# Will this change to a Trainium2 kernel pass its check?

The kernel runs 3 model parts in a row (loftr, wavlm, wan) on the 8 cores of one Trainium2 chip. It is written with Tile and Bass and kept as a source tree under src/, which a build step joins into one file. The check builds it, runs it in the instruction-level simulator with the race detector on, and compares the outputs with a reference. The source before the change passes.

## The change

~~~diff
--- a/src/schedule.py
+++ b/src/schedule.py
@@ -31,28 +31,28 @@
         attention.attend, opened("loftr.y"),
     ),
     "loftr.out": (
-        turn_vectors("second"), mlp.out_projection, load(*(f"loftr.w_mdown|{q}" for q in range(4)), "wavlm.w_q", "wavlm.w_k", "wavlm.w_v", "wavlm.w_o"),
+        turn_vectors("second"), mlp.out_projection, load(*(f"loftr.w_mdown|{q}" for q in range(4)), "wavlm.w_q", "wavlm.w_k", "wavlm.w_v"),
         batch("tables", "gpsimd", other_tables, wavlm_load.positions), fill(1.5),
     ),
     "loftr.up": (tables(GELU), mlp.up),
     "loftr.down": (
         mlp.down, tables(LOGS), mlp.rows, turn_vectors("later"), wavlm_load.gains, rope.tables,
-        load("wavlm.w_up", "wavlm.w_down", "wan.w_mod/a", "wan.w_ck"), batch("memory", "sync", wan_load.memory), fill(1.7),
+        load("wavlm.w_o", "wavlm.w_up", "wavlm.w_down", "wan.w_mod/a", "wan.w_ck"), fill(1.7),
     ),
     "wavlm.qkv": (wavlm_qkv.qkv,),
     "wavlm.attn": (
-        wavlm_attention.attend, load("wan.w_cv", "wan.w_k", "wan.w_q"),
+        wavlm_attention.attend, load("wan.w_cv"), batch("memory", "sync", wan_load.memory), load("wan.w_k"),
         opened("wavlm.h2"), wavlm_mlp.fold, fill(2.8),
     ),
     "wavlm.out": (wavlm_out.out_projection,),
     "wavlm.gather": (
         wavlm_out.gather_rows, arrived(*WAVLM_PIECES),
-        tables(GELU), mod.silu, memory.columns, wavlm_out.residual_rows, load("wan.w_mod:0/b", "wan.w_mod:1/b"),
+        tables(GELU), mod.silu, memory.columns, wavlm_out.residual_rows, load("wan.w_mod:0/b", "wan.w_q"),
         memory.keys, step(mod.modulation, "a"), step(mod.send, "a"), memory.key_sums, step(rope.send_stats, "cstat"), make_pairs,
     ),
     "wavlm.mlp": (wavlm_mlp.mlp, close, opened("wan.x"), tables(LOGS)),
     "wan.mod": (
-        wavlm_mlp.start_reduce, memory.values, load("wan.w_v", "wan.w_o|0"), memory.key_roots, fill(2.2),
+        wavlm_mlp.start_reduce, memory.values, load("wan.w_mod:1/b", "wan.w_v", "wan.w_o|0"), memory.key_roots, fill(2.2),
     ),
     "wan.memory": (),
     "wavlm.reduce": (step(wavlm_mlp.reduce, fold.gain_and_bias),),
@@ -87,11 +87,11 @@
     "wan.out": (wan_out.out_projection,),
     "wan.queries": (cross.queries,),
     "wan.cross": (cross.cross,),
-    "wan.crossout": (wan_out.cross_out,),
+    "wan.crossout": (mod.gate5, wan_mlp.bias_rows, wan_out.cross_out),
     "wan.gather": (
         wan_out.gather_rows, close, load("wan.w_down"),
         opened("wan.parts"), mlp.send_output, enter.send_output, tables(GELU),
-        mod.gate5, wan_mlp.bias_rows, fill(3),
+        wan_mlp.fold, fill(1.3),
     ),
     "wan.up": (wan_mlp.up, wan_mlp.residual),
     "wan.down": (arrived("loftr.y_all"), arrived("wavlm.y_all"), mlp.output, wavlm_mlp.output, wan_mlp.down),
--- a/src/wan/config.py
+++ b/src/wan/config.py
@@ -8,6 +8,7 @@
 EPS = 1e-6
 SCALE = 0.088388348
 SINGLE = (3, 9, 4, 10, 5, 11)
+H2 = ((0, 0, 1), (0, 1, 2), (0, 2, 3), (1, 0, 3))
 PIECES = tuple(f"wan.xT_{j}" for j in range(3))
 ALL = ("core_a", "core_b", "hbm")
 COLUMN_VECTORS = (
--- a/src/wan/load.py
+++ b/src/wan/load.py
@@ -1,17 +1,16 @@
 from src.common.own import own_heads
 from src.common.stream import Load
-from src.wavlm.config import PIECES as WAVLM_PIECES
 from src.wan.config import HTILE, N_ROWS, OWN_BIASES, PIECES, ROW_BIASES, SINGLE
 LOADS = [
     Load("wan.w_mod/a", share=(384, 0)), Load("wan.w_ck", own=256),
-    Load("wan.w_cv", own=256, gate="wavlm.mix"), Load("wan.w_k", own=256), Load("wan.w_q", own=256),
-    Load("wan.w_mod:0/b", share=(768, 3072), gate=WAVLM_PIECES[2]), Load("wan.w_mod:1/b", share=(768, 3072)),
-    Load("wan.w_v", own=256, gate="wavlm.parts + 3 us"), Load("wan.w_o|0", piece=256),
+    Load("wan.w_cv", own=256, gate="wavlm.mix"), Load("wan.w_k", own=256),
+    Load("wan.w_mod:0/b", share=(768, 3072), gate="wavlm.h2 + 3 us"), Load("wan.w_q", own=256),
+    Load("wan.w_mod:1/b", share=(768, 3072), gate="wavlm.parts + 3 us"), Load("wan.w_v", own=256), Load("wan.w_o|0", piece=256),
     Load("wan.w_o|1", gate="wan.xT + 3 us"), Load("wan.w_o|2", piece=256),
     Load("wan.w_o|3", gate="wan.stat_q"), Load("wan.w_cq|0"), Load("wan.w_cq|2", piece=256),
     Load("wan.w_cq#3", gate="wan.mix + 1 us"), *(Load(f"wan.w_cq#{f}") for f in SINGLE[1:]),
     Load("wan.w_co|0"), Load("wan.w_co|2"), *(Load(f"wan.w_co#{f}") for f in SINGLE),
-    *(Load(f"wan.w_up|{q}") for q in (0, 2, 1, 3)), Load("wan.w_down", rows=HTILE, gate="wan.h2b", piece=768),
+    *(Load(f"wan.w_up|{q}") for q in (0, 2, 1, 3)), Load("wan.w_down", rows=HTILE, gate="wan.h2_3", piece=768),
 ]
 def zeros(k):
     k.live["wan.rows"] = rows = k.sbuf("wan.rows")
--- a/src/wan/mlp.py
+++ b/src/wan/mlp.py
@@ -2,29 +2,51 @@
 from src.common.exchange import SWAP_ROWS, store
 from src.common.linear import accumulate, row_pick
 from src.common.pipe import Pipe, copy
-from src.common.types import ACT, ALU, PART
-from src.wan.config import D, HALF, HTILE, HTILES, N_ROWS, ROW_BIASES, TOKENS
+from src.common.types import ACT, ALU, BF16, PART
+from src.common.warm import WIDE
+from src.wan.config import D, H2, HALF, HTILE, HTILES, N_ROWS, ROW_BIASES, TILES, TOKENS
+from src.wan.mod import vector
 from src.wavlm.qkv import by_feature
+def fold(k):
+    nc, t, bias = k.nc, k.live, k.small("wan_fold_up", [128, TILES], BF16)
+    nc.vector.tensor_copy(bias[:], vector(k, 3))
+    ps = k.psum([HTILE, HTILES, WIDE])
+    for m in range(HTILES):
+        for f in range(TILES):
+            w = t[f"wan.w_up|{f // 3}"][:, f % 3, m * HTILE : (m + 1) * HTILE]
+            nc.tensor.matmul(ps[:, m, :], w, bias[:, f : f + 1].to_broadcast([128, WIDE]), start=f == 0, stop=f == TILES - 1)
+    for q in (0, 2, 1, 3):
+        t[f"wan.w_upf|{q}"] = out = k.sbuf(f"wan.w_upf|{q}")
+        for i in range(3):
+            w, gain = t[f"wan.w_up|{q}"][:, i, :], t["wan.gain4"][:, 3 * q + i : 3 * q + i + 1]
+            if q % 2:
+                nc.scalar.activation(out[:, i, :], w, ACT.Copy, scale=gain)
+            else:
+                nc.vector.tensor_scalar_mul(out[:, i, :], w, gain)
+    t["wan.b_up"] = out = k.small("wan_b_up", [HTILE, HTILES])
+    nc.vector.tensor_tensor(out[:], ps[:, :, 0], k.vectors["wan_b_up"][0:HTILE, :], ALU.add)
 def up(k):
     t = k.live
     t["wan.hid"] = hid = [k.sbuf("wan.hid") for _ in range(HTILES)]
-    w, bias = [t[f"wan.w_up|{q}"] for q in range(4)], k.vectors["wan_b_up"]
-    halves_in = [t["wan.h2a"], t["wan.h2b"]]
+    w, bias = [t[f"wan.w_upf|{q}"] for q in range(4)], t["wan.b_up"]
     banks = [k.psum([HTILE, 512], kind="five") for _ in range(HTILES)]
-    def pairs(c, m):
-        h2T = by_feature(halves_in[c], 6)
-        return [(w[2 * h + c][:, j, m * HTILE : (m + 1) * HTILE], h2T[:, 2 * j + h, :, :]) for j in range(3) for h in range(2)]
-    for m, ps in enumerate(banks):
-        accumulate(k.nc, ps[:], pairs(0, m), stop=False)
+    def pairs(n, m):
+        c, lo, hi = H2[n]
+        h2T = by_feature(t[f"wan.h2_{n}"], 2 * (hi - lo))
+        return [(w[2 * h + c][:, j, m * HTILE : (m + 1) * HTILE], h2T[:, 2 * (j - lo) + h, :, :]) for j in range(lo, hi) for h in range(2)]
+    last = len(H2) - 1
+    for n in range(last):
+        for m, ps in enumerate(banks):
+            accumulate(k.nc, ps[:], pairs(n, m), start=n == 0, stop=False)
     pe, _, act = k.pipe_semaphores()
     keys = {(act, m + 1): [hid[m], banks[m]] for m in range(HTILES)}
-    keys |= {(pe, HTILES): [w[1], w[3], halves_in[1]], (act, HTILES): [*keys[act, HTILES], k.vectors.tile("wan_b_up")]}
+    keys |= {(pe, HTILES): [w[1], w[3], t[f"wan.h2_{last}"]], (act, HTILES): [*keys[act, HTILES], bias]}
     with k.tc.tile_critical(name="wan_up", done=keys):
         for m, ps in enumerate(banks):
-            accumulate(k.nc, ps[:], pairs(1, m), start=False).then_inc(pe, 1)
+            accumulate(k.nc, ps[:], pairs(last, m), start=False).then_inc(pe, 1)
             k.nc.scalar.wait_ge(pe, m + 1)
             out = hid[m][0:HTILE, :]
-            k.nc.scalar.activation(out, ps[:], ACT.Gelu_apprx_tanh, bias=bias[0:HTILE, m : m + 1]).then_inc(act, 1)
+            k.nc.scalar.activation(out, ps[:], ACT.Gelu_apprx_tanh, bias=bias[:, m : m + 1]).then_inc(act, 1)
 def residual(k):
     nc, t = k.nc, k.live
     gate, x3, tmp = t["wan.gate5"], t["wan.x3"], k.sbuf("wan.last")
@@ -89,9 +111,8 @@
     d.residual()
     d.parts(jobs[0:11])
     d.rows(0)
-    d.parts(jobs[11:15])
+    d.parts(jobs[11:16])
     d.rows(1)
-    d.parts(jobs[15:16])
     d.rows(2)
     k.live["wan.down"] = d
 def reduce(k):
--- a/src/wan/out.py
+++ b/src/wan/out.py
@@ -2,9 +2,9 @@
 from src.common.exchange import SLOTS
 from src.common.linear import row_pick
 from src.common.norm import normalize
-from src.common.types import ACT, ALU
-from src.wan.mod import vector
-from src.wan.config import D, EPS, HALF, N_ROWS, ROW_BIASES, TILES, TOKENS
+from src.common.types import ALU
+from src.common.pipe import copy
+from src.wan.config import D, EPS, H2, HALF, N_ROWS, ROW_BIASES, TILES, TOKENS
 def slots():
     return [((c, j, h), 6 * h + 3 * c + j) for c in range(2) for j in range(3) for h in range(2)]
 def column(tile, slot):
@@ -66,19 +66,11 @@
     for c in range(2):
         normalize(k, x3n[:, chunk(c)], x3[:, chunk(c)], mean, rstd)
 def gather_rows(k):
-    nc, t, h2 = k.nc, k.live, k.sbuf("wan.h2")
-    gain, bias = t["wan.gain4"][:], vector(k, 3)
-    for c in range(2):
-        ps = halves.turn(k, t["wan.x3n"][:, chunk(c)], 3)
-        out = halves.by_half(h2[:, c, :].rearrange("p (j c) -> p j c", j=3))
-        if c == 0:
-            tmp = k.sbuf("wan.h2t")
-            nc.vector.tensor_tensor(tmp[:], halves.by_half(ps[:]), halves.spread(gain, 6, 3 * c, 3), ALU.mult)
-            nc.vector.tensor_tensor(out, tmp[:], halves.spread(bias, 6, 3 * c, 3), ALU.add)
-        else:
-            for j in range(3):
-                for h in range(2):
-                    f = 6 * h + 3 * c + j
-                    nc.scalar.activation(out[:, j, h, :], halves.by_half(ps[:])[:, j, h, :], ACT.Identity, bias=bias[:, f : f + 1], scale=gain[:, f : f + 1])
-        k.exchange.send("wan.h2" + "ab"[c], SLOTS, h2[:, c, :])
+    t, h2, ps = k.live, k.sbuf("wan.h2"), {}
+    for n, (c, lo, hi) in enumerate(H2):
+        if c not in ps:
+            ps[c] = halves.turn(k, t["wan.x3n"][:, chunk(c)], 3)
+        out = h2[:, c, lo * 128 : hi * 128]
+        copy(k.nc.scalar if c else k.nc.vector, out, ps[c][:, lo:hi, :].rearrange("p j c -> p (j c)"))
+        k.exchange.send(f"wan.h2_{n}", SLOTS, out)
 
--- a/src/wan/plan.py
+++ b/src/wan/plan.py
@@ -1,16 +1,16 @@
 from src.common.arena import Buf
 from src.common.types import BF16, F32
-from src.wan.config import D, HALF, HEADS, HIDDEN, HTILES, MEMORY, PIECES, SINGLE, TILES, TOKENS
+from src.wan.config import D, H2, HALF, HEADS, HIDDEN, HTILES, MEMORY, PIECES, SINGLE, TILES, TOKENS
 def quarters(name, width, *first_and_last):
     return [Buf(f"wan.w_{name}|{q}", (3, width), BF16, first, last) for q, (first, last) in enumerate(first_and_last)]
 WEIGHTS = [
     Buf("wan.w_mod:0/b", (6, 768), BF16, "wavlm.gather", "wan.values"),
-    Buf("wan.w_mod:1/b", (6, 768), BF16, "wavlm.gather", "wan.values"),
+    Buf("wan.w_mod:1/b", (6, 768), BF16, "wan.mod", "wan.values"),
     Buf("wan.w_mod/a", (TILES, 384), BF16, "loftr.down", "wavlm.gather"),
     Buf("wan.w_ck", (TILES, 256), BF16, "loftr.down", "wavlm.gather"),
     Buf("wan.w_cv", (TILES, 256), BF16, "wavlm.attn", "wan.mod"),
     Buf("wan.w_k", (TILES, 256), BF16, "wavlm.attn", "wan.values"),
-    Buf("wan.w_q", (TILES, 256), BF16, "wavlm.attn", "wan.values"),
+    Buf("wan.w_q", (TILES, 256), BF16, "wavlm.gather", "wan.values"),
     Buf("wan.w_v", (TILES, 256), BF16, "wan.mod", "wan.values"),
     *quarters("o", D, *[(first, "wan.out") for first in ("wan.mod", "wan.values", "wan.values", "wan.qk")]),
     *(Buf(f"wan.w_cq|{q}", (3, D), BF16, "wan.qk", "wan.queries") for q in (0, 2)),
@@ -27,7 +27,7 @@
     Buf("wan.twice", (4, 64, 2), BF16, "loftr.down", "loftr.down", bufs=2),
     Buf("wan.cosT", (512,), BF16, "loftr.down", "wan.rope"),
     Buf("wan.sinT", (512,), BF16, "loftr.down", "wan.rope"),
-    Buf("wan.mem", (2, D), BF16, "loftr.down", "wavlm.gather"),
+    Buf("wan.mem", (2, D), BF16, "wavlm.attn", "wavlm.gather"),
     Buf("wan.memT", (TILES, MEMORY), BF16, "wavlm.gather", "wan.mod"),
     Buf("wan.silu", (TILES,), BF16, "wavlm.attn", "wan.attn"),
     Buf("wan.mod_own/b", (6,), F32, "wan.values", "wan.queries"),
@@ -35,7 +35,7 @@
     Buf("wan.mod_own/a", (3,), F32, "wavlm.attn", "wan.mod"),
     Buf("wan.mod/a", (24,), F32, "wavlm.attn", "wan.reduce"),
     Buf("wan.gate2", (HALF,), F32, "wan.gates", "wan.out"),
-    Buf("wan.gate5", (D,), F32, "wan.gather", "wan.down"),
+    Buf("wan.gate5", (D,), F32, "wan.crossout", "wan.down"),
     Buf("wan.ck", (2, MEMORY), BF16, "wavlm.gather", "wan.crossout"),
     Buf("wan.cv", (2, 256), BF16, "wavlm.gather", "wan.crossout"),
     Buf("wan.csq", (2, MEMORY), BF16, "wavlm.gather", "wan.values"),
@@ -86,15 +86,14 @@
     Buf("wan.cmix", (2, 3, 128), BF16, "wan.cross", "wan.crossout"),
     Buf("wan.x3", (HALF,), F32, "wan.crossout", "wan.up"),
     Buf("wan.x3n", (HALF,), BF16, "wan.crossout", "wan.gather"),
-    Buf("wan.h2t", (3, 2, TOKENS), BF16, "wan.gather", "wan.gather", bufs=2),
     Buf("wan.h2", (2, 6 * TOKENS), BF16, "wan.gather", "wan.down"),
-    Buf("wan.h2a", (8, 6 * TOKENS), BF16, "wan.gates", "wan.up"),
-    Buf("wan.h2b", (8, 6 * TOKENS), BF16, "wan.gates", "wan.up"),
+    *(Buf(f"wan.h2_{n}", (8, (hi - lo) * 2 * TOKENS), BF16, "wan.gates", "wan.up") for n, (_, lo, hi) in enumerate(H2)),
+    *(Buf(f"wan.w_upf|{q}", (3, HIDDEN), BF16, "wan.gather", "wan.up") for q in range(4)),
     Buf("wan.hid", (512,), BF16, "wan.up", "wan.down", bufs=HTILES),
     *(Buf(f"wan.part_{tile}", (D,), BF16, "wan.down", "wan.end") for tile in range(4)),
     *(Buf(f"wan.parts_{tile}", (D,), BF16, "wan.gather", "wan.reduce") for tile in range(4)),
     Buf("wan.last", (HALF,), F32, "wan.up", "wan.up"),
-    Buf("wan.b_down", (HALF,), BF16, "wan.gather", "wan.up"),
+    Buf("wan.b_down", (HALF,), BF16, "wan.crossout", "wan.up"),
     Buf("wan.x3_high", (HALF,), BF16, "wan.up", "wan.down"),
     Buf("wan.x3_low", (HALF,), BF16, "wan.up", "wan.down"),
     Buf("wan.y", (HALF,), BF16, "wan.down", "wan.end", bufs=4),
@@ -103,7 +102,7 @@
 BUFS = [*WEIGHTS, *EARLY, *SELF, *CROSS]
 EXCHANGES = {
     "wan.x": (*PIECES, "wan.stat_k_all", "wan.stat_q_all", "wan.mod/b", "wan.cv_hbm", "wan.ck_hbm", "wan.mix_0", "wan.mix_1"),
-    "wan.h2": ("wan.h2a", "wan.h2b"),
+    "wan.h2": tuple(f"wan.h2_{n}" for n in range(len(H2))),
     "wan.parts": ("loftr.y_all", "wavlm.y_all", *(f"wan.parts_{tile}" for tile in range(4)), "wan.y_01", "wan.y_2", "wan.y_3"),
 }
 SHARED = {
--- a/src/wavlm/load.py
+++ b/src/wavlm/load.py
@@ -5,7 +5,7 @@
 from src.common.stream import Load
 from src.common.types import PART
 from src.wavlm.config import HALF, ROW_BIASES, ROW_GAINS, TOKENS
-LOADS = [Load(f"wavlm.w_{name}", own=128) for name in "qkv"] + [Load("wavlm.w_o"), Load("wavlm.w_up", gate="loftr.y"), Load("wavlm.w_down")]
+LOADS = [Load(f"wavlm.w_{name}", own=128) for name in "qkv"] + [Load("wavlm.w_o", gate="loftr.y + 3 us"), Load("wavlm.w_up"), Load("wavlm.w_down")]
 def zeros(k):
     for name, rows, engine in (("rows", 3, k.nc.gpsimd), ("gain_rows", PART, k.nc.vector), ("kp", PART, k.nc.vector)):
         k.live["wavlm." + name] = tile = k.sbuf("wavlm." + name)
@@ -24,7 +24,9 @@
         for h, p in HALVES:
             row = k.live["wavlm.gain_rows"][:, HALF * h : HALF * (h + 1)]
             k.nc.tensor.matmul(ps[p, :], row_pick(k, PART, i, TOKENS), row, start=True, stop=True)
-        k.nc.scalar.copy(gains[:, i, :], ps[:])
+        one = k.nc.scalar.copy(gains[:, i, :], ps[:])
+        if i == 2:
+            k.mark("loftr.y + 3 us", one)
 def positions(k, batch):
     k.live["wavlm.pos"] = pos = k.sbuf("wavlm.pos")
     bias = k.ins["wavlm_pos_bias"]
--- a/src/wavlm/out.py
+++ b/src/wavlm/out.py
@@ -21,5 +21,5 @@
     t, x1, tmp = k.live, k.sbuf("wavlm.x1"), k.sbuf("wavlm.z2")
     halves.scale_rows(k, x1[:], t["wavlm.z"][:], *t["wavlm.stats"], t["wavlm.gains"][:, 0, :], t["wavlm.gains"][:, 1, :], tmp[:])
     t["wavlm.x1_parts"] = parts = [k.sbuf("wavlm.x1_high"), k.sbuf("wavlm.x1_low")]
-    halves.two_parts(k, parts[0][:], parts[1][:], x1[:])
+    k.mark("wavlm.h2 + 3 us", halves.two_parts(k, parts[0][:], parts[1][:], x1[:]))
 
~~~

## Review

The change moves weight loads, gates and buffer lifetimes. Which steps and loads stand in src/schedule.py before the change, and in what order?

~~~text
$ cat -n src/schedule.py | sed -n '1,80p'
1	from concourse import mybir
2	from src.common import consts, halves, vectors, warm
3	from src.common.kernel import Kernel
4	from src.common.stages import STAGES
5	from src.common.steps import arrived, batch, close, fill, ident, load, make_pairs, opened, other_tables, step, tables, turn_vectors, vectors_of
6	from src.loftr import attention, load as loftr_load, mlp, plan as loftr_plan
7	from src.wan import attention as wan_attention, cross, enter, fold, load as wan_load, memory, mlp as wan_mlp, mod
8	from src.wan import out as wan_out, plan as wan_plan, qkv as wan_qkv, rope
9	from src.wavlm import attention as wavlm_attention, load as wavlm_load, mlp as wavlm_mlp, out as wavlm_out
10	from src.wavlm import plan as wavlm_plan, qkv as wavlm_qkv
11	from src.wan.config import SINGLE
12	from src.wavlm.config import PIECES as WAVLM_PIECES
13	PLAN = [*consts.BUFS, *halves.BUFS, *warm.BUFS, *vectors.BUFS, *loftr_plan.BUFS, *wavlm_plan.BUFS, *wan_plan.BUFS]
14	LOADS = [*loftr_load.LOADS, *wavlm_load.LOADS, *wan_load.LOADS]
15	EXCHANGES = {**loftr_plan.EXCHANGES, **wavlm_plan.EXCHANGES, **wan_plan.EXCHANGES}
16	SHARED = {**loftr_plan.SHARED, **wavlm_plan.SHARED, **wan_plan.SHARED}
17	ORDERED = {getattr(mybir.EngineType, e) for e in ("SP", "PE", "DVE", "Activation", "Pool")}
18	def singles(name):
19	    return [f"wan.w_{name}#{f}" for f in SINGLE]
20	LOGS, GELU = "natural_log_exp_and_others", "gelu_apprx_tanh_and_others"
21	WORK = {
22	    "start": (
23	        loftr_load.tokens, tables(LOGS), loftr_load.zeros, wavlm_load.zeros, wan_load.zeros,
24	        batch("ident", "scalar", ident), batch("first", "scalar", vectors_of("first")), loftr_load.last_tokens, batch("own", "gpsimd", vectors_of("own"), loftr_load.own),
25	        load("loftr.w_k", "loftr.w_q", "loftr.w_v"), batch("small", "sync", vectors_of("second"), loftr_load.small), load("loftr.w_o", "loftr.w_mup:0", "loftr.w_mup:1"), batch("rows", "gpsimd", loftr_load.rows),
26	        batch("later", "sync", vectors_of("later"), wavlm_load.small, wan_load.small, wan_load.angles),
27	        opened("loftr.mix"), fill(2.8),
28	    ),
29	    "loftr.qkv": (attention.heads,),
30	    "loftr.attn": (
31	        attention.attend, opened("loftr.y"),
32	    ),
33	    "loftr.out": (
34	        turn_vectors("second"), mlp.out_projection, load(*(f"loftr.w_mdown|{q}" for q in range(4)), "wavlm.w_q", "wavlm.w_k", "wavlm.w_v", "wavlm.w_o"),
35	        batch("tables", "gpsimd", other_tables, wavlm_load.positions), fill(1.5),
36	    ),
37	    "loftr.up": (tables(GELU), mlp.up),
38	    "loftr.down": (
39	        mlp.down, tables(LOGS), mlp.rows, turn_vectors("later"), wavlm_load.gains, rope.tables,
40	        load("wavlm.w_up", "wavlm.w_down", "wan.w_mod/a", "wan.w_ck"), batch("memory", "sync", wan_load.memory), fill(1.7),
41	    ),
42	    "wavlm.qkv": (wavlm_qkv.qkv,),
43	    "wavlm.attn": (
44	        wavlm_attention.attend, load("wan.w_cv", "wan.w_k", "wan.w_q"),
45	        opened("wavlm.h2"), wavlm_mlp.fold, fill(2.8),
46	    ),
47	    "wavlm.out": (wavlm_out.out_projection,),
48	    "wavlm.gather": (
49	        wavlm_out.gather_rows, arrived(*WAVLM_PIECES),
50	        tables(GELU), mod.silu, memory.columns, wavlm_out.residual_rows, load("wan.w_mod:0/b", "wan.w_mod:1/b"),
51	        memory.keys, step(mod.modulation, "a"), step(mod.send, "a"), memory.key_sums, step(rope.send_stats, "cstat"), make_pairs,
52	    ),
53	    "wavlm.mlp": (wavlm_mlp.mlp, close, opened("wan.x"), tables(LOGS)),
54	    "wan.mod": (
55	        wavlm_mlp.start_reduce, memory.values, load("wan.w_v", "wan.w_o|0"), memory.key_roots, fill(2.2),
56	    ),
57	    "wan.memory": (),
58	    "wavlm.reduce": (step(wavlm_mlp.reduce, fold.gain_and_bias),),
59	    "wavlm.end": (),
60	    "wan.x": (enter.enter,),
61	    "wan.values": (
62	        memory.scale_keys, step(fold.weights, "k"), step(fold.weights, "q"), load("wan.w_o|1", "wan.w_o|2"),
63	        fold.column_biases, step(mod.modulation, "b"), step(fold.late_weights, "v"), fill(1.3),
64	    ),
65	    "wan.qk": (
66	        wan_qkv.project, step(wan_qkv.squares, "k"), step(wan_qkv.squares, "q"), step(wan_qkv.columns, "k", 0, "dve"),
67	        step(wan_qkv.stats, "k"), step(rope.send_stats, "stat_k"), step(rope.products, "k", 0), step(wan_qkv.columns, "q", 0, "dve"),
68	        step(wan_qkv.stats, "q"), step(rope.send_stats, "stat_q"), step(mod.send, "b"), step(memory.send, "ck"), step(memory.send, "cv"),
69	        load("wan.w_o|3", "wan.w_cq|0", "wan.w_cq|2"), arrived("wan.stat_k_all", "wan.stat_q_all"), enter.residual,
70	        step(wan_qkv.columns, "k", 1, "act"), step(wan_qkv.columns, "q", 1, "act"),
71	        step(rope.turn, "k", 0), step(rope.products, "q", 0), step(rope.turn, "q", 0), step(rope.products, "k", 1),
72	    ),
73	    "wan.v": (
74	        step(rope.roots, "k"), step(rope.turn, "k", 1), step(rope.products, "q", 1), fill(0.65), rope.key_scale, step(rope.turn, "q", 1),
75	        step(rope.scale_key, 0), step(wan_qkv.values, (0,)),
76	    ),
77	    "wan.rope": (
78	        step(rope.roots, "q"), rope.query_scale, wan_attention.start, step(wan_qkv.values, (1,)),
79	        arrived("wan.ck_hbm"), step(memory.fetch, "ck"),
80	    ),
~~~

Lines 38 to 41 of src/schedule.py put wavlm_load.gains ahead of the loads of the loftr.down stage, and line 50 puts wavlm_out.residual_rows ahead of the load of wan.w_mod. How does src/common/stream.py bind gates, order queues and sequence loads?

~~~text
$ cat -n src/common/stream.py | sed -n '1,80p'
1	import re
2	from dataclasses import dataclass
3	from src.common.order import after
4	from src.common.own import own_heads, own_share
5	from src.common.types import PART
6	RING = 8
7	PIECE = 1536
8	@dataclass(frozen=True)
9	class Load:
10	    buf: str
11	    own: int = 0
12	    share: tuple = ()
13	    rows: int = PART
14	    gate: str = ""
15	    piece: int = PIECE
16	class Batch:
17	    def __init__(self, k, queue, name):
18	        self.k, self.queue, self.name, self.items, self.tiles = k, queue, name, [], []
19	    def add(self, tile, out, src):
20	        self.items.append((out, src))
21	        if not any(tile is t for t in self.tiles):
22	            self.tiles.append(tile)
23	    def issue(self, gate=""):
24	        k = self.k
25	        sem = k.tc.alloc_semaphore("batch_" + self.name)
26	        with k.tc.tile_critical(name="batch_" + self.name, done={(sem, 16 * len(self.items)): self.tiles}) as section:
27	            for out, src in self.items:
28	                self.queue.dma_start(out=out, in_=src).then_inc(sem, 16)
29	        if gate:
30	            after(k.tc, section, k.exchange.sent[gate], "the exchange has the DMA engines to itself")
31	class Stream:
32	    def __init__(self, k, loads):
33	        self.k, self.loads, self.count = k, {load.buf: load for load in loads}, 0
34	        self.ring = [k.tc.alloc_semaphore(f"stream{i}") for i in range(RING)]
35	    def issue(self, *names):
36	        for name in names:
37	            self._issue(self.loads.pop(name))
38	    def _issue(self, load):
39	        k = self.k
40	        sem, self.count = self.ring[self.count % RING], self.count + 1
41	        k.live[load.buf] = tile = k.sbuf(load.buf)
42	        name, kind, part = re.fullmatch(r"([^/:|#]+)([:|#]?)(\d*)(?:/.*)?", load.buf).groups()
43	        src = k.ins[name.replace(".", "_")].rearrange("(k p) n -> p k n", p=load.rows)
44	        if load.share:
45	            src = src[:, :, own_share(k.pid, *load.share)]
46	        if load.own:
47	            src = src[:, :, own_heads(k.pid, load.own)]
48	        if kind:
49	            n = src.shape[1] // {":": 2, "|": 4, "#": src.shape[1]}[kind]
50	            src = src[:, n * int(part) : n * (int(part) + 1), :]
51	        n = -(-src.shape[2] // load.piece)
52	        width = src.shape[2] // n
53	        with k.tc.tile_critical(name="load_" + re.sub(r"\W", "_", load.buf), done={(sem, 16 * n): [tile]}) as section:
54	            for lo in range(0, n * width, width):
55	                at = slice(lo, lo + width)
56	                k.nc.sync.dma_start(out=tile[0 : load.rows, :, at], in_=src[:, :, at]).then_inc(sem, 16)
57	        if load.gate:
58	            after(k.tc, section, k.exchange.sent[load.gate], "the exchange has the DMA engines to itself")
~~~

Stream issues loads on sync in call order with gates from exchange.sent. The change gives new first stages to five Buf entries of src/wan/plan.py. How does src/common/arena.py place a Buf, and can two placed buffers whose lifetimes meet share bytes?

~~~text
$ cat -n src/common/arena.py | sed -n '1,80p'
1	import re
2	from dataclasses import dataclass
3	from src.common.stages import at
4	from src.common.types import F32, PART
5	SBUF_BYTES = 209_000
6	BANK = 2048
7	@dataclass(frozen=True)
8	class Buf:
9	    name: str
10	    shape: tuple
11	    dtype: object
12	    first: str
13	    last: str
14	    bufs: int = 1
15	    rows: int = PART
16	    @property
17	    def bytes(self):
18	        n = 4 if self.dtype == F32 else 2
19	        for d in self.shape:
20	            n *= d
21	        return -(-n // 32) * 32
22	    def meets(self, other):
23	        return at(self.first) <= at(other.last) and at(other.first) <= at(self.last)
24	def place(bufs):
25	    placed = []
26	    for b in sorted(bufs, key=lambda b: (-b.bytes * b.bufs, b.name)):
27	        size, low = b.bytes * b.bufs, 0
28	        for start, end, _ in sorted((s, e, o.name) for s, e, o in placed if b.meets(o)):
29	            if start - low >= size:
30	                break
31	            low = max(low, end)
32	        placed.append((low, low + size, b))
33	    top = max(e for _, e, _ in placed)
34	    assert top <= SBUF_BYTES, f"the plan needs {top} bytes of a partition"
35	    return {b.name: s for s, _, b in placed}, top
36	class Live(dict):
37	    def __init__(self, bufs):
38	        super().__init__()
39	        self.bufs, self.stage = bufs, "start"
40	    def __getitem__(self, name):
41	        b = self.bufs.get(name)
42	        assert b is None or at(b.first) <= at(self.stage) <= at(b.last), f"{name} in {self.stage}: planned for {b.first} ... {b.last}"
43	        return super().__getitem__(name)
44	class Arena:
45	    def __init__(self, tc, pool, psum, bufs):
46	        self.tc, self.pool, self.banks = tc, pool, psum
47	        self.bufs = {b.name: b for b in bufs}
48	        assert len(self.bufs) == len(bufs), "two buffers of one name"
49	        self.offsets, self.top = place(bufs)
50	        self.live = Live(self.bufs)
51	    def sbuf(self, name, rows=None):
52	        b = self.bufs[name]
53	        assert at(b.first) <= at(self.live.stage) <= at(b.last), f"{name} taken in {self.live.stage}: planned for {b.first} ... {b.last}"
54	        shape = [rows or b.rows, *b.shape]
55	        return self.pool.tile(shape, b.dtype, name=re.sub(r"\W", "_", name), tag=name, bufs=b.bufs, offset=self.offsets[name])
56	    def psum(self, shape, dtype=F32, kind="one"):
57	        return self.banks.tile(shape, dtype, name="ps_" + kind, tag=kind, **KINDS[kind])
58	KINDS = {
59	    "one": dict(offset=0, bufs=7), "five": dict(offset=0, bufs=5), "sums": dict(offset=5 * BANK, bufs=2),
60	    "warm": dict(offset=7 * BANK, bufs=1),
61	}
~~~

Line 26 of src/common/arena.py packs by size and line 34 bounds the plan's top at 209000 bytes, and meets in line 23 keeps overlapping lifetimes apart. The change splits wan.h2 into four pieces. How does src/common/exchange.py allocate semaphores and tiles in open, count in send, and wait in close?

~~~text
$ cat -n src/common/exchange.py | sed -n '1,80p'
1	from src.common.types import BF16, CORES
2	GROUP = [list(range(CORES))]
3	class Exchange:
4	    def __init__(self, k, buffers, shared):
5	        self.k, self.buffers, self.shared = k, buffers, shared
6	        self.arrived = {}
7	        self.sent = {}
8	        self.open_name = None
9	    def open(self, name, stream=None):
10	        k = self.k
11	        for b in self.buffers[name]:
12	            k.live[b] = self._in_hbm(b) if b in self.shared else k.sbuf(b)
13	        outs = [self._all(b) for b in self.buffers[name]]
14	        self.open_name, self.block = name, k.tc.collective(replica_groups=GROUP, shared_outs=outs, sems=len(outs), stream=stream)
15	        self.cc = self.block.__enter__()
16	        self.incs = {b: (sem, 0) for b, sem in zip(self.buffers[name], self.cc.sems)}
17	    def _in_hbm(self, name):
18	        return self.k.nc.dram_tensor(name.replace(".", "_"), list(self.shared[name]), BF16, addr_space="Shared")
19	    def _all(self, name):
20	        return self.k.live[name][:, :] if name in self.shared else self.k.live[name][:]
21	    def send(self, buf, form, src, dst=None, **more):
22	        name = self.buffers[self.open_name][buf] if isinstance(buf, int) else buf
23	        dst, (sem, inc) = self.k.live[name][:] if dst is None else dst, self.incs[name]
24	        self.incs[name] = sem, inc + self.cc.remote_dma_broadcast_einops(dst, src, remote_sem=sem, **form, **more)
25	        self.sent[self.open_name] = self.sent[name] = self.cc.last_trigger
26	    def wait(self, *names):
27	        for name in names:
28	            wait = self.cc.wait_inc(*self.incs.pop(name), acquire=[self._all(name)])
29	            self.arrived.setdefault(self.open_name, wait)
30	            self.arrived[name] = wait
31	    def close(self):
32	        self.wait(*self.incs)
33	        self.block.__exit__(None, None, None)
34	        self.open_name = None
35	SLOTS = dict(repeat="R p c -> S p R c")
36	ROWS = dict(repeat="R (j t) c -> S (R j) t c")
37	TILE_MAJOR_ROWS = dict(repeat="R (t j) c -> S (R j) t c")
38	SWAP_COLUMNS = dict(rearrange="R p S c -> S p R c")
39	SWAP_ROWS = dict(rearrange="R (S j) c -> S (R j) c")
40	SWAP_TILE_ROWS = dict(rearrange="R (S j) t c -> S (R j) t c")
41	def by_token(rows, tiles):
42	    return rows[:, :].rearrange("(t m) c -> m t c", t=tiles)
43	def store(k, queue, out, rows):
44	    n = out.shape[1] // 2
45	    with k.tc.If(k.pids[queue] == 0):
46	        for at in (slice(0, n), slice(n, 2 * n)):
47	            queue.dma_start(out=out[:, at], in_=rows[:, at])
~~~

Lines 25 to 33 of src/common/exchange.py show sent and arrived keyed by piece names, with close waiting on every pending piece. The change moves gate5 and bias_rows before cross_out. In src/wan/mlp.py, what does bias_rows touch?

~~~text
$ cat -n src/wan/mlp.py | sed -n '1,80p'
1	from src.common import halves
2	from src.common.exchange import SWAP_ROWS, store
3	from src.common.linear import accumulate, row_pick
4	from src.common.pipe import Pipe, copy
5	from src.common.types import ACT, ALU, PART
6	from src.wan.config import D, HALF, HTILE, HTILES, N_ROWS, ROW_BIASES, TOKENS
7	from src.wavlm.qkv import by_feature
8	def up(k):
9	    t = k.live
10	    t["wan.hid"] = hid = [k.sbuf("wan.hid") for _ in range(HTILES)]
11	    w, bias = [t[f"wan.w_up|{q}"] for q in range(4)], k.vectors["wan_b_up"]
12	    halves_in = [t["wan.h2a"], t["wan.h2b"]]
13	    banks = [k.psum([HTILE, 512], kind="five") for _ in range(HTILES)]
14	    def pairs(c, m):
15	        h2T = by_feature(halves_in[c], 6)
16	        return [(w[2 * h + c][:, j, m * HTILE : (m + 1) * HTILE], h2T[:, 2 * j + h, :, :]) for j in range(3) for h in range(2)]
17	    for m, ps in enumerate(banks):
18	        accumulate(k.nc, ps[:], pairs(0, m), stop=False)
19	    pe, _, act = k.pipe_semaphores()
20	    keys = {(act, m + 1): [hid[m], banks[m]] for m in range(HTILES)}
21	    keys |= {(pe, HTILES): [w[1], w[3], halves_in[1]], (act, HTILES): [*keys[act, HTILES], k.vectors.tile("wan_b_up")]}
22	    with k.tc.tile_critical(name="wan_up", done=keys):
23	        for m, ps in enumerate(banks):
24	            accumulate(k.nc, ps[:], pairs(1, m), start=False).then_inc(pe, 1)
25	            k.nc.scalar.wait_ge(pe, m + 1)
26	            out = hid[m][0:HTILE, :]
27	            k.nc.scalar.activation(out, ps[:], ACT.Gelu_apprx_tanh, bias=bias[0:HTILE, m : m + 1]).then_inc(act, 1)
28	def residual(k):
29	    nc, t = k.nc, k.live
30	    gate, x3, tmp = t["wan.gate5"], t["wan.x3"], k.sbuf("wan.last")
31	    for h, p in halves.HALVES:
32	        at = slice(HALF * h, HALF * h + HALF)
33	        nc.vector.tensor_tensor(tmp[p, :], t["wan.b_down"][p, :], gate[p, at], ALU.mult)
34	    nc.vector.tensor_tensor(x3[:], x3[:], tmp[:], ALU.add)
35	    t["wan.x3_high"], t["wan.x3_low"] = high, low = k.sbuf("wan.x3_high"), k.sbuf("wan.x3_low")
36	    halves.two_parts(k, high[:], low[:], x3[:])
37	def bias_rows(k):
38	    rows, row = k.live["wan.rows"], ROW_BIASES.index("b_down")
39	    k.live["wan.b_down"] = out = k.sbuf("wan.b_down")
40	    for c in range(2):
41	        ps = k.psum([128, 384])
42	        pick = row_pick(k, N_ROWS, row, TOKENS)
43	        halves.bias(k, ps, pick, lambda h: rows[0:N_ROWS, HALF * h + 384 * c : HALF * h + 384 * c + 384], stop=True)
44	        k.nc.vector.tensor_copy(out[:, 384 * c : 384 * c + 384], ps[:])
45	class Down:
46	    def __init__(self, k):
47	        self.k, self.sums = k, [k.psum([128, 384], kind="sums") for _ in range(2)]
48	        self.rings = [[k.psum([128, 512], kind="five") for _ in range(n)] for n in (3, 2)]
49	        self.n = 0
50	    def residual(self):
51	        for c, ps in enumerate(self.sums):
52	            for name in ("high", "low"):
53	                x = self.k.live["wan.x3_" + name][:, 384 * c : 384 * c + 384]
54	                self.k.nc.tensor.matmul(ps[:], self.k.consts.ident, x, start=name == "high", stop=True, skip_group_check=True)
55	    def parts(self, jobs):
56	        k, t = self.k, self.k.live
57	        hid, w, pipe = t["wan.hid"], t["wan.w_down"], Pipe(k, f"wan_down{self.n}", self.rings[self.n % 2])
58	        self.n += 1
59	        pipe.touch("pe", *hid, w)
60	        pipe.touch("dve", t["wan.gate5"])
61	        for tile, n in jobs:
62	            part = t.get(f"wan.part_{tile}")
63	            if part is None:
64	                t[f"wan.part_{tile}"] = part = k.sbuf(f"wan.part_{tile}")
65	            out, lo = part[:, 384 * n : 384 * n + 384], 384 * n
66	            pairs = [(hid[m][0:HTILE, tile::4], w[0:HTILE, m, lo : lo + 384]) for m in range(HTILES)]
67	            gate = t["wan.gate5"][:, lo : lo + 384]
68	            pipe.job([128, 384], pairs, "dve", lambda e, ps, out=out, gate=gate: e.tensor_tensor(out, ps, gate, ALU.mult))
69	            if n == 3 or (tile, n) == jobs[-1]:
70	                pipe.finished(part)
71	        pipe.run(late=3 if self.n == 1 else 0)
72	        for tile, n in jobs:
73	            if n == 3:
74	                k.exchange.send(f"wan.parts_{tile}", SWAP_ROWS, t[f"wan.part_{tile}"][:], sizes=dict(j=16))
75	    def rows(self, tile):
76	        k, t, y = self.k, self.k.live, self.k.sbuf("wan.y")
77	        k.exchange.wait(f"wan.parts_{tile}")
78	        for c, ps in enumerate(self.sums):
79	            for h, p in halves.HALVES:
80	                part = t[f"wan.parts_{tile}"][:, HALF * h + 384 * c : HALF * h + 384 * c + 384]
~~~

What do two_parts, turn, by_half and bias in src/common/halves.py return, and on which engines do they act?

~~~text
$ cat -n src/common/halves.py | sed -n '1,80p'
1	from src.common.arena import Buf
2	from src.common.norm import inverse_root
3	from src.common.types import ACT, ALU, BF16
4	from src.common.warm import NS
5	BUFS = [Buf("halves.junk", (384,), BF16, "wavlm.out", "wan.crossout", bufs=2)]
6	ROWS = 64
7	HALVES = ((0, slice(0, 64)), (1, slice(64, 128)))
8	def bias(k, ps, pick, row, stop=False):
9	    for h, p in HALVES:
10	        k.nc.tensor.matmul(ps[p, :], pick, row(h), start=True, stop=stop)
11	def project(k, ps, lhs, rhs, stop=True):
12	    for i, left in enumerate(lhs):
13	        for h, p in HALVES:
14	            k.nc.tensor.matmul(ps[p, :], left, rhs(i, h), start=False, stop=stop and i == len(lhs) - 1)
15	def sums(k, name, n=1):
16	    return k.small(name + "_sums", [128, 2, n])
17	def add_squares(k, out, x, i=0):
18	    k.nc.scalar.activation(k.sbuf("halves.junk")[:, 0 : x.shape[1]], x, ACT.Square, accum_out=out[:, 1, i : i + 1])
19	def moments(k, x, name):
20	    raw, out = k.small(name + "_raw", [128, k.nc.vector.BN_STATS_DIM]), sums(k, name)
21	    k.nc.vector.bn_stats(raw[:], x)
22	    k.nc.vector.bn_aggr(out[:, :, 0], raw[:])
23	    k.nc.vector.scalar_tensor_tensor(out[:, 1, :], out[:, 0, :], out[:, 0, :], out[:, 1, :], op0=ALU.mult, op1=ALU.add)
24	    return out
25	def stats(k, total, pair, eps, name, meanwhile=lambda k: None):
26	    nc, ps, n = k.nc, k.psum([128, 2]), total.shape[2]
27	    for i in range(n):
28	        nc.tensor.matmul(ps[:], pair, total[:, :, i], start=i == 0, stop=i == n - 1)
29	    k.warm.fill(4 * NS)
30	    meanwhile(k)
31	    minus, rstd = k.small(name + "_minus", [128, 1]), k.small(name + "_rstd", [128, 1])
32	    nc.vector.tensor_scalar(minus[:], ps[:, 0:1], ps[:, 0:1], ps[:, 1:2], op0=ALU.mult, op1=ALU.subtract)
33	    inverse_root(k, rstd[:], minus[:], eps, scale=-1.0)
34	    return ps[:, 0:1], rstd[:]
35	def turn(k, rows, tiles):
36	    ps = k.psum([128, tiles, 128], BF16)
37	    for i in range(tiles):
38	        k.nc.tensor.transpose(ps[:, i, :], rows[:, i * 128 : (i + 1) * 128], k.consts.ident)
39	    return ps
40	def by_half(ap):
41	    return ap.rearrange("p j (h t) -> p j h t", h=2)
42	def spread(columns, tiles, lo=0, n=None):
43	    n = n or tiles
44	    view = columns.rearrange("p (h j) -> p j h", h=2)[:, lo : lo + n, :]
45	    return view.unsqueeze(3).to_broadcast([128, n, 2, ROWS])
46	def scale_rows(k, out, x, mean, rstd, gain, bias, tmp, total=None):
47	    k.nc.vector.scalar_tensor_tensor(tmp, x, mean, gain, op0=ALU.subtract, op1=ALU.mult)
48	    return k.nc.vector.scalar_tensor_tensor(out, tmp, rstd, bias, op0=ALU.mult, op1=ALU.add, accum_out=total)
49	def two_parts(k, high, low, x):
50	    k.nc.vector.tensor_copy(high, x)
51	    return k.nc.vector.tensor_tensor(low, x, high, ALU.subtract)
~~~

Lines 48 to 51 of src/common/halves.py show that two_parts returns its vector instruction, so the mark of residual_rows has an instruction to bind. What do gate5, gain and vector in src/wan/mod.py read?

~~~text
$ cat -n src/wan/mod.py | sed -n '1,75p'
1	from src.common.exchange import SLOTS
2	from src.common.halves import HALVES
3	from src.common.pipe import copy
4	from src.common.types import ACT, ALU, BF16, F32
5	from src.common.warm import WIDE
6	from src.wan.config import TILES, TOKENS
7	PARTS = {"a": (3, "wan_b_mod"), "b": (6, "wan_b_mod+")}
8	def silu(k):
9	    nc, cond = k.nc, k.vectors["wan_cond"]
10	    half, k.live["wan.silu"] = k.small("wan_half", [128, TILES]), k.sbuf("wan.silu")
11	    nc.scalar.activation(half[:], cond, ACT.Tanh, scale=0.5)
12	    nc.vector.tensor_scalar(half[:], half[:], 1.0, 0.5, op0=ALU.add, op1=ALU.mult)
13	    nc.vector.tensor_tensor(k.live["wan.silu"][:], half[:], cond, ALU.mult)
14	def modulation(k, part):
15	    nc, t, (tiles, bias) = k.nc, k.live, PARTS[part]
16	    w = [t["wan.w_mod/a"]] if part == "a" else [t[f"wan.w_mod:{n}/b"] for n in range(2)]
17	    x, ps, n = t["wan.silu"], k.psum([128, tiles, WIDE]), TILES // len(w)
18	    for m in range(tiles):
19	        for i in range(TILES):
20	            weights = w[i // n][:, i % n, m * 128 : (m + 1) * 128]
21	            nc.tensor.matmul(ps[:, m, :], weights, x[:, i : i + 1].to_broadcast([128, WIDE]), start=i == 0, stop=i == TILES - 1)
22	    t["wan.mod_own/" + part] = own = k.sbuf("wan.mod_own/" + part)
23	    nc.vector.tensor_tensor(own[:], ps[:, :, 0], k.vectors[bias], ALU.add)
24	def send(k, part):
25	    all_cores = k.live["wan.mod/" + part][:].rearrange("p (r m) -> p r m", r=8)
26	    k.exchange.send("wan.mod/" + part, SLOTS, k.live["wan.mod_own/" + part][:], all_cores)
27	def vector(k, i):
28	    part, at = ("a", i) if i < 2 else ("b", i - 2)
29	    return k.live["wan.mod/" + part][:, TILES * at : TILES * at + TILES]
30	def gain(k, i):
31	    k.live[f"wan.gain{i}"] = gain = k.scratch.tile([128, TILES], F32, name=f"wan_gain{i}", tag=f"wan_gain{i}", bufs=1)
32	    k.nc.vector.tensor_scalar_add(gain[:], vector(k, i), 1.0)
33	def _two_parts(k, i):
34	    high, low = k.small("wan_high", [128, TILES], BF16), k.small("wan_low", [128, TILES], BF16)
35	    k.nc.vector.tensor_copy(high[:], vector(k, i))
36	    k.nc.vector.tensor_tensor(low[:], vector(k, i), high[:], ALU.subtract)
37	    return high, low
38	def gate2(k):
39	    high, low = _two_parts(k, 2)
40	    k.live["wan.gate2"] = gate = k.sbuf("wan.gate2")
41	    for c in range(2):
42	        ps = k.psum([128, 3, 128])
43	        for n in range(3):
44	            for h, p in HALVES:
45	                f = 6 * h + 3 * c + n
46	                for part in (high, low):
47	                    lhs = part[:, f : f + 1].to_broadcast([128, TOKENS])
48	                    k.nc.tensor.matmul(ps[p, n, :], lhs, k.consts.ident, start=part is high, stop=part is low)
49	        one = k.nc.vector.tensor_copy(gate[:, 384 * c : 384 * c + 384], ps[:].rearrange("p n c -> p (n c)"))
50	        if c == 0:
51	            k.mark("wan.mix + 1 us", one)
52	def gate5(k):
53	    high, low = _two_parts(k, 5)
54	    k.live["wan.gate5"] = gate = k.sbuf("wan.gate5")
55	    for c in range(4):
56	        ps = k.psum([128, 3, 128])
57	        for n in range(3):
58	            for part in (high, low):
59	                lhs = part[:, 3 * c + n : 3 * c + n + 1].to_broadcast([128, 128])
60	                k.nc.tensor.matmul(ps[:, n, :], lhs, k.consts.ident, start=part is high, stop=part is low)
61	        copy(k.nc.scalar if c % 2 else k.nc.vector, gate[:, 384 * c : 384 * c + 384], ps[:].rearrange("p n c -> p (n c)"))
~~~

Lines 52 to 61 of src/wan/mod.py show that gate5 takes four banks of kind one, and lines 40 to 41 of src/wan/mlp.py show that bias_rows takes two more. Hazards so far: bank slots held over from wan.cross, plan top, gate cycles, lost lifetimes. Does cross_out in src/wan/out.py use banks or tiles begun earlier?

~~~text
$ cat -n src/wan/out.py | sed -n '1,80p'
1	from src.common import halves
2	from src.common.exchange import SLOTS
3	from src.common.linear import row_pick
4	from src.common.norm import normalize
5	from src.common.types import ACT, ALU
6	from src.wan.mod import vector
7	from src.wan.config import D, EPS, HALF, N_ROWS, ROW_BIASES, TILES, TOKENS
8	def slots():
9	    return [((c, j, h), 6 * h + 3 * c + j) for c in range(2) for j in range(3) for h in range(2)]
10	def column(tile, slot):
11	    c, j, h = slot
12	    return tile[:, c, j, 64 * h : 64 * h + 64]
13	class Project:
14	    def __init__(self, k, name):
15	        self.k, self.name, self.row = k, "wan.w_" + name, ROW_BIASES.index("b_" + name)
16	        self.ps, rows = [k.psum([128, 384]), k.psum([128, 384])], k.live["wan.rows"]
17	        for c, ps in enumerate(self.ps):
18	            halves.bias(k, ps, row_pick(k, N_ROWS, self.row, TOKENS), lambda h: rows[0:N_ROWS, self.at(c)[h]])
19	    def at(self, c):
20	        return [slice(HALF * h + 384 * c, HALF * h + 384 * c + 384) for h in range(2)]
21	    def weights(self, f, columns):
22	        single = self.k.live.get(f"{self.name}#{f}")
23	        return self.k.live[f"{self.name}|{f // 3}"][:, f % 3, columns] if single is None else single[:, 0, columns]
24	    def add(self, c, lhs, last=True):
25	        halves.project(self.k, self.ps[c], [x for _, x in lhs], lambda i, h: self.weights(lhs[i][0], self.at(c)[h]), stop=last)
26	        return self.ps[c]
27	    def finish(self, lhs, emit):
28	        for one in lhs[:-2]:
29	            for c in range(2):
30	                self.add(c, [one], last=False)
31	        for c in range(2):
32	            emit(c, self.add(c, lhs[-2:]))
33	def chunk(c):
34	    return slice(384 * c, 384 * c + 384)
35	def heads_of(k, h):
36	    return [(2 * r + h, k.live[f"wan.mix_{h}"][:, r, :]) for r in range(TILES // 2)]
37	def first_heads(k):
38	    k.live["wan.project"] = project = Project(k, "o")
39	    for c in range(2):
40	        project.add(c, heads_of(k, 0), last=False)
41	def out_projection(k):
42	    nc, t = k.nc, k.live
43	    t["wan.x2"], t["wan.x2b"] = x2, x2b = k.sbuf("wan.x2"), k.sbuf("wan.x2b")
44	    project, lhs = t["wan.project"], heads_of(k, 1)
45	    for c in range(2):
46	        at, ps = chunk(c), project.add(c, lhs)
47	        nc.vector.tensor_tensor(x2[:, at], ps[:], t["wan.gate2"][:, at], ALU.mult)
48	        nc.vector.tensor_tensor(x2b[:, at], x2[:, at], t["wan.res"][:, at], ALU.add)
49	def out_residual(k):
50	    for c in range(2):
51	        x2 = k.live["wan.x2"][:, chunk(c)]
52	        k.nc.vector.tensor_tensor(x2, x2, k.live["wan.res"][:, chunk(c)], ALU.add)
53	def cross_out(k):
54	    nc, t = k.nc, k.live
55	    t["wan.x3"], t["wan.x3n"] = x3, x3n = k.sbuf("wan.x3"), k.sbuf("wan.x3n")
56	    total = halves.sums(k, "wan_ln2", 2)
57	    lhs = [[(f, column(t["wan.cmix"], slot)) for slot, f in slots() if slot[0] == step] for step in range(2)]
58	    def residual(c, ps):
59	        x = x3[:, chunk(c)]
60	        nc.vector.scalar_tensor_tensor(x, ps[:], 1.0, t["wan.x2"][:, chunk(c)], op0=ALU.mult, op1=ALU.add, accum_out=total[:, 0, c : c + 1])
61	        halves.add_squares(k, total, x, c)
62	    for c in range(2):
63	        t["wan.project"].add(c, lhs[0], last=False)
64	    t["wan.project"].finish(lhs[1], residual)
65	    mean, rstd = halves.stats(k, total, k.consts.pairs[D], EPS, "wan_ln2")
66	    for c in range(2):
67	        normalize(k, x3n[:, chunk(c)], x3[:, chunk(c)], mean, rstd)
68	def gather_rows(k):
69	    nc, t, h2 = k.nc, k.live, k.sbuf("wan.h2")
70	    gain, bias = t["wan.gain4"][:], vector(k, 3)
71	    for c in range(2):
72	        ps = halves.turn(k, t["wan.x3n"][:, chunk(c)], 3)
73	        out = halves.by_half(h2[:, c, :].rearrange("p (j c) -> p j c", j=3))
74	        if c == 0:
75	            tmp = k.sbuf("wan.h2t")
76	            nc.vector.tensor_tensor(tmp[:], halves.by_half(ps[:]), halves.spread(gain, 6, 3 * c, 3), ALU.mult)
77	            nc.vector.tensor_tensor(out, tmp[:], halves.spread(bias, 6, 3 * c, 3), ALU.add)
78	        else:
79	            for j in range(3):
80	                for h in range(2):
~~~

Lines 62 to 64 of src/wan/out.py show cross_out finishing sums in the banks of t["wan.project"], which Project takes in its constructor; gate5 and bias_rows would now take six more of kind one ahead of it. Where does src/wan/cross.py construct that Project, and which banks does it take afterwards?

~~~text
$ cat -n src/wan/cross.py | sed -n '1,80p'
1	from src.common import halves
2	from src.common.linear import accumulate
3	from src.common.norm import inverse_root
4	from src.common.pipeline import pipelined
5	from src.common.softmax import Softmax
6	from src.common.types import ACT, ALU, AX
7	from src.common.warm import NS
8	from src.wan.config import D, EPS, SCALE, TILES
9	from src.wan.out import Project, chunk, column, out_residual, slots
10	def queries(k):
11	    nc, t = k.nc, k.live
12	    x2T, cq, t["wan.cqT"] = k.sbuf("wan.x2T"), k.sbuf("wan.cq"), k.sbuf("wan.cqT")
13	    sums, gain = k.small("wan_cq_sums", [128, 2]), k.small("wan_cq_gain", [128, TILES])
14	    nc.vector.tensor_tensor(gain[:], k.vectors["wan_g_cqn"], k.vectors["wan_g_ckn"], ALU.mult)
15	    out_residual(k)
16	    lhs = [[(f, column(x2T, slot)) for slot, f in slots() if slot[0] == step] for step in range(2)]
17	    nc.scalar.copy(x2T[:, 0, :, :], halves.turn(k, t["wan.x2b"][:, chunk(0)], 3)[:])
18	    project = Project(k, "cq")
19	    project.add(0, lhs[0], last=False)
20	    nc.scalar.copy(x2T[:, 1, :, :], halves.turn(k, t["wan.x2b"][:, chunk(1)], 3)[:])
21	    project.add(1, lhs[0], last=False)
22	    def rows(c, ps):
23	        nc.vector.tensor_copy(cq[:, chunk(c)], ps[:])
24	        nc.scalar.activation(k.sbuf("wan.junk")[:], ps[:], ACT.Square, accum_out=sums[:, c : c + 1])
25	    project.finish(lhs[1], rows)
26	    for c in range(2):
27	        out = halves.by_half(t["wan.cqT"][:, c, :, :])
28	        nc.vector.tensor_tensor(out, halves.by_half(halves.turn(k, cq[:, chunk(c)], 3)[:]), halves.spread(gain[:], 6, 3 * c, 3), ALU.mult)
29	    scale, ps = k.small("wan_cq_scale", [128, 1]), k.psum([128, 2])
30	    nc.tensor.matmul(ps[:], k.consts.pair_mean, sums[:], start=True, stop=True)
31	    nc.vector.reduce_sum(scale[:], ps[:], axis=AX.X)
32	    inverse_root(k, scale[:], scale[:], EPS, 2.0 / D)
33	    nc.vector.tensor_scalar_mul(scale[:], scale[:], SCALE)
34	    t["wan.cscale"] = scale
35	class Cross:
36	    def __init__(self, k):
37	        self.k, self.soft = k, Softmax(k, 1, "wan_csoft")
38	        self.keys = k.live["wan.ck_all"]
39	        self.ps, self.p, self.total, self.turned, self.pT, self.out = {}, {}, {}, {}, {}, {}
40	    def heads(self, u):
41	        c, j = divmod(u, 3)
42	        return [(h, p, 6 * h + 3 * c + j, (c, j, h)) for h, p in halves.HALVES]
43	    def scores(self, u):
44	        self.ps[u] = ps = self.k.psum([128, 1, 256])
45	        for _, p, head, slot in self.heads(u):
46	            self.k.nc.tensor.matmul(ps[p, 0, :], column(self.k.live["wan.cqT"], slot), self.keys[:, head, :], start=True, stop=True)
47	        self.k.warm.fill(2 * NS if u < 5 else NS)
48	    def exponents(self, u):
49	        self.p[u] = self.k.sbuf("wan.cp")
50	        self.total[u] = self.soft.exponents(self.p[u], self.ps.pop(u)[:], scale=self.k.live["wan.cscale"][:])
51	    def turn(self, u):
52	        k, p = self.k, self.p.pop(u)
53	        self.soft.divide(p, self.total.pop(u))
54	        if u == 5:
55	            k.live["wan.project"] = Project(k, "co")
56	        self.turned[u] = halves.turn(k, p[:, 0, :], 2)
57	        k.warm.fill(2 * NS if u == 5 else 0)
58	    def copy(self, u):
59	        self.pT[u] = self.k.sbuf("wan.cpT")
60	        self.k.nc.scalar.copy(self.pT[u][:], self.turned.pop(u)[:])
61	    def values(self, u):
62	        k, (c, j), pT = self.k, divmod(u, 3), self.pT.pop(u)
63	        if j == 0:
64	            self.out[c] = k.psum([128, 3, 128])
65	        for h, _, head, _ in self.heads(u):
66	            pairs = [(k.live["wan.cv_all"][:, head // 2, key, head % 2 * 128 : head % 2 * 128 + 128], pT[:, key, 64 * h : 64 * h + 64]) for key in range(2)]
67	            accumulate(k.nc, self.out[c][:, j, 64 * h : 64 * h + 64], pairs)
68	        if j == 2:
69	            k.nc.scalar.copy(k.live["wan.cmix"][:, c, :, :], self.out.pop(c)[:])
70	def cross(k):
71	    k.live["wan.cmix"] = k.sbuf("wan.cmix")
72	    a = Cross(k)
73	    pipelined(6, (0, a.scores), (1, a.exponents), (2, a.turn), (2, a.copy), (3, a.values))
~~~

Line 55 of src/wan/cross.py takes two of the seven banks of kind one for Project, and line 56 takes one after them. Four of gate5 fill the seven; bias_rows needs two more. Do the pages under docs/ say how a tag's bufs slots are reused and whether an allocation whose holder is read later is refused as a deadlock?

~~~text
$ grep -rnE '(bufs|slot).*(oldest|rotat|reuse|wait|free|deadlock|cycle)' docs
(library or docs, not printed)
~~~

The grep pointed to docs/trainium-docs/programming-models/02-tile.md: line 206 on an unrunnable written order, and lines 224 and 247 on allocation from a free pool. What do lines 198 to 262 say of manual order and of the moment at which a slot becomes free?

~~~text
$ cat -n docs/trainium-docs/programming-models/02-tile.md | sed -n '196,262p'
(library or docs, not printed)
~~~

Line 206 of the page says that, in a manual-schedule region, the compile stops on a written order where an instruction waits for a slot that nothing but later work of its own engine gives back. Line 224 has the scheduler take slots from a free pool, so bias_rows likely need not take a Project bank. Which lifetimes in src/wan/plan.py cover wan.mod/b, wan.rows and wan.w_up?

~~~text
$ cat -n src/wan/plan.py | sed -n '5,84p'
5	    return [Buf(f"wan.w_{name}|{q}", (3, width), BF16, first, last) for q, (first, last) in enumerate(first_and_last)]
6	WEIGHTS = [
7	    Buf("wan.w_mod:0/b", (6, 768), BF16, "wavlm.gather", "wan.values"),
8	    Buf("wan.w_mod:1/b", (6, 768), BF16, "wavlm.gather", "wan.values"),
9	    Buf("wan.w_mod/a", (TILES, 384), BF16, "loftr.down", "wavlm.gather"),
10	    Buf("wan.w_ck", (TILES, 256), BF16, "loftr.down", "wavlm.gather"),
11	    Buf("wan.w_cv", (TILES, 256), BF16, "wavlm.attn", "wan.mod"),
12	    Buf("wan.w_k", (TILES, 256), BF16, "wavlm.attn", "wan.values"),
13	    Buf("wan.w_q", (TILES, 256), BF16, "wavlm.attn", "wan.values"),
14	    Buf("wan.w_v", (TILES, 256), BF16, "wan.mod", "wan.values"),
15	    *quarters("o", D, *[(first, "wan.out") for first in ("wan.mod", "wan.values", "wan.values", "wan.qk")]),
16	    *(Buf(f"wan.w_cq|{q}", (3, D), BF16, "wan.qk", "wan.queries") for q in (0, 2)),
17	    *(Buf(f"wan.w_co|{q}", (3, D), BF16, "wan.gates", "wan.crossout") for q in (0, 2)),
18	    *(Buf(f"wan.w_cq#{f}", (1, D), BF16, "wan.gates", "wan.queries") for f in SINGLE),
19	    *(Buf(f"wan.w_co#{f}", (1, D), BF16, "wan.gates", "wan.crossout") for f in SINGLE),
20	    *quarters("up", HIDDEN, *[("wan.gates", "wan.up")] * 4),
21	    Buf("wan.w_down", (HTILES, D), BF16, "wan.gather", "wan.down"),
22	]
23	EARLY = [
24	    Buf("wan.rows", (D,), BF16, "start", "wan.reduce"),
25	    Buf("wan.cos_in", (4, 64), BF16, "start", "loftr.down"),
26	    Buf("wan.sin_in", (4, 64), BF16, "start", "loftr.down"),
27	    Buf("wan.twice", (4, 64, 2), BF16, "loftr.down", "loftr.down", bufs=2),
28	    Buf("wan.cosT", (512,), BF16, "loftr.down", "wan.rope"),
29	    Buf("wan.sinT", (512,), BF16, "loftr.down", "wan.rope"),
30	    Buf("wan.mem", (2, D), BF16, "loftr.down", "wavlm.gather"),
31	    Buf("wan.memT", (TILES, MEMORY), BF16, "wavlm.gather", "wan.mod"),
32	    Buf("wan.silu", (TILES,), BF16, "wavlm.attn", "wan.attn"),
33	    Buf("wan.mod_own/b", (6,), F32, "wan.values", "wan.queries"),
34	    Buf("wan.mod/b", (48,), F32, "wavlm.mlp", "wan.reduce"),
35	    Buf("wan.mod_own/a", (3,), F32, "wavlm.attn", "wan.mod"),
36	    Buf("wan.mod/a", (24,), F32, "wavlm.attn", "wan.reduce"),
37	    Buf("wan.gate2", (HALF,), F32, "wan.gates", "wan.out"),
38	    Buf("wan.gate5", (D,), F32, "wan.gather", "wan.down"),
39	    Buf("wan.ck", (2, MEMORY), BF16, "wavlm.gather", "wan.crossout"),
40	    Buf("wan.cv", (2, 256), BF16, "wavlm.gather", "wan.crossout"),
41	    Buf("wan.csq", (2, MEMORY), BF16, "wavlm.gather", "wan.values"),
42	    Buf("wan.cstat", (MEMORY,), F32, "wavlm.gather", "wavlm.end"),
43	    Buf("wan.cstat_all", (MEMORY,), F32, "wavlm.attn", "wan.mod"),
44	    Buf("wan.crk", (MEMORY,), F32, "wan.mod", "wan.values"),
45	    Buf("wan.ck_all", (HEADS, MEMORY), BF16, "wan.v", "wan.cross"),
46	    Buf("wan.cv_all", (HEADS // 2, 2, 256), BF16, "wan.gates", "wan.cross"),
47	]
48	SELF = [
49	    Buf("wan.w_qf", (6, 256), BF16, "wavlm.mlp", "wan.qk"),
50	    Buf("wan.w_kf", (6, 256), BF16, "wavlm.mlp", "wan.qk"),
51	    Buf("wan.w_vf", (6, 256), BF16, "wavlm.mlp", "wan.attn"),
52	    *(Buf("wan.fold_" + name, (6, 256), F32, "wavlm.reduce", "wan.values") for name in ("k", "q", "v", "v+")),
53	    Buf("wan.fold_b", (10,), F32, "wan.x", "wan.attn"),
54	    Buf("wan.xn", (384,), BF16, "wan.x", "wan.x"),
55	    Buf("wan.x", (3, 128), BF16, "wan.x", "wan.v"),
56	    *(Buf(piece, (8, 2 * TOKENS), BF16, "wavlm.mlp", "wan.v") for piece in PIECES),
57	    Buf("wan.xTv", (6, 512), BF16, "wan.qk", "wan.attn"),
58	    Buf("wan.sq", (2, 512), BF16, "wan.qk", "wan.qk", bufs=2),
59	    Buf("wan.qg", (2, 512), BF16, "wan.qk", "wan.v"),
60	    Buf("wan.kg", (2, 512), BF16, "wan.qk", "wan.v"),
61	    Buf("wan.v", (4, 256), BF16, "wan.v", "wan.attn"),
62	    Buf("wan.stat_q", (4,), F32, "wan.qk", "wan.attn"),
63	    Buf("wan.stat_k", (4,), F32, "wan.qk", "wan.attn"),
64	    Buf("wan.stat_q_all", (32,), F32, "wavlm.mlp", "wan.rope"),
65	    Buf("wan.stat_k_all", (32,), F32, "wavlm.mlp", "wan.rope"),
66	    Buf("wan.rq", (4,), F32, "wan.rope", "wan.attn"),
67	    Buf("wan.t1", (512,), BF16, "wan.qk", "wan.v", bufs=4),
68	    Buf("wan.t2", (512,), BF16, "wan.qk", "wan.v", bufs=4),
69	    Buf("wan.qT", (2, 512), BF16, "wan.qk", "wan.attn"),
70	    Buf("wan.kT", (2, 512), BF16, "wan.qk", "wan.attn"),
71	    Buf("wan.p", (1, 512), BF16, "wan.attn", "wan.attn", bufs=3),
72	    Buf("wan.pT", (4, 512), BF16, "wan.attn", "wan.attn", bufs=2),
73	    Buf("wan.mix", (2, 8, TOKENS), BF16, "wan.rope", "wan.queries"),
74	    *(Buf(f"wan.mix_{h}", (8, TOKENS), BF16, "wavlm.mlp", "wan.out") for h in range(2)),
75	]
76	CROSS = [
77	    Buf("wan.res", (HALF,), BF16, "wan.qk", "wan.queries"),
78	    Buf("wan.x2", (HALF,), F32, "wan.out", "wan.crossout"),
79	    Buf("wan.x2b", (HALF,), BF16, "wan.out", "wan.queries"),
80	    Buf("wan.x2T", (2, 3, 128), BF16, "wan.queries", "wan.queries"),
81	    Buf("wan.cq", (HALF,), BF16, "wan.queries", "wan.queries"),
82	    Buf("wan.junk", (384,), F32, "wan.queries", "wan.queries", bufs=2),
83	    Buf("wan.cqT", (2, 3, 128), BF16, "wan.queries", "wan.cross"),
84	    Buf("wan.cp", (1, MEMORY), BF16, "wan.cross", "wan.cross", bufs=3),
~~~

Lines 20, 24 and 34 of src/wan/plan.py keep wan.rows and wan.mod/b to wan.reduce and w_up to wan.up, so the moved reads keep their tiles. The choice of slot rests on line 224 of 02-tile.md; plan top was not computed. Does the changed kernel pass with bias_rows ahead of cross_out?

## Verdict

1. The change folds gain 4 into w_upf (scaled copies of w_up) and modulation vector 3, through w_up, into b_up, splits wan.h2 into four pieces, moves gate5 and bias_rows before cross_out, reorders loads and merges the last two down pipes.
2. Heaviest risk: src/wan/cross.py line 55 holds two of seven banks (arena.py line 59) until cross_out reads them (out.py lines 62 to 64). Line 56 takes one, gate5 four and bias_rows two. Strict rotation would put the sixth later bank on a held one and deadlock. Line 224 of 02-tile.md names a free pool, and gate5's copies stand ahead of bias_rows, so a slot likely frees. This stays open, weighed as safe.
3. Gates: gains and residual_rows stand before their loads in the schedule; two_parts returns its instruction (halves.py line 51). These waits point backward.
4. Lifetimes: plan.py lines 20, 24 and 34 cover w_up, rows and mod/b where the moved steps read them.
5. wan_up lists w_upf 1 and 3, h2_3, hidden tiles, banks and bias in done; close waits for every pending piece (exchange.py line 32).
6. Plan top was not computed; arena.py line 34 decides it. Open, likely safe.

Forecast: passes.

## The check

~~~text
tile_stack_loftr_wavlm_wan.py: 47 modules, 2224 lines
Relative error of output 0 in the simulator: 3.004e-03
Relative error of output 1 in the simulator: 8.233e-03
Relative error of output 2 in the simulator: 7.893e-03
1 passed
~~~

## What the pass rests on

The changed kernel passed, with the largest relative error 8.233e-03, though the output does not show why. In wan_up, the activation of each bank stands behind a count of the tensor engine. Which exact lines of src/wan/mlp.py now hold that wait, and what else orders the activation behind the matmuls of the last piece?

~~~text
$ cat -n src/wan/mlp.py | sed -n '1,52p'
1	from src.common import halves
2	from src.common.exchange import SWAP_ROWS, store
3	from src.common.linear import accumulate, row_pick
4	from src.common.pipe import Pipe, copy
5	from src.common.types import ACT, ALU, BF16, PART
6	from src.common.warm import WIDE
7	from src.wan.config import D, H2, HALF, HTILE, HTILES, N_ROWS, ROW_BIASES, TILES, TOKENS
8	from src.wan.mod import vector
9	from src.wavlm.qkv import by_feature
10	def fold(k):
11	    nc, t, bias = k.nc, k.live, k.small("wan_fold_up", [128, TILES], BF16)
12	    nc.vector.tensor_copy(bias[:], vector(k, 3))
13	    ps = k.psum([HTILE, HTILES, WIDE])
14	    for m in range(HTILES):
15	        for f in range(TILES):
16	            w = t[f"wan.w_up|{f // 3}"][:, f % 3, m * HTILE : (m + 1) * HTILE]
17	            nc.tensor.matmul(ps[:, m, :], w, bias[:, f : f + 1].to_broadcast([128, WIDE]), start=f == 0, stop=f == TILES - 1)
18	    for q in (0, 2, 1, 3):
19	        t[f"wan.w_upf|{q}"] = out = k.sbuf(f"wan.w_upf|{q}")
20	        for i in range(3):
21	            w, gain = t[f"wan.w_up|{q}"][:, i, :], t["wan.gain4"][:, 3 * q + i : 3 * q + i + 1]
22	            if q % 2:
23	                nc.scalar.activation(out[:, i, :], w, ACT.Copy, scale=gain)
24	            else:
25	                nc.vector.tensor_scalar_mul(out[:, i, :], w, gain)
26	    t["wan.b_up"] = out = k.small("wan_b_up", [HTILE, HTILES])
27	    nc.vector.tensor_tensor(out[:], ps[:, :, 0], k.vectors["wan_b_up"][0:HTILE, :], ALU.add)
28	def up(k):
29	    t = k.live
30	    t["wan.hid"] = hid = [k.sbuf("wan.hid") for _ in range(HTILES)]
31	    w, bias = [t[f"wan.w_upf|{q}"] for q in range(4)], t["wan.b_up"]
32	    banks = [k.psum([HTILE, 512], kind="five") for _ in range(HTILES)]
33	    def pairs(n, m):
34	        c, lo, hi = H2[n]
35	        h2T = by_feature(t[f"wan.h2_{n}"], 2 * (hi - lo))
36	        return [(w[2 * h + c][:, j, m * HTILE : (m + 1) * HTILE], h2T[:, 2 * (j - lo) + h, :, :]) for j in range(lo, hi) for h in range(2)]
37	    last = len(H2) - 1
38	    for n in range(last):
39	        for m, ps in enumerate(banks):
40	            accumulate(k.nc, ps[:], pairs(n, m), start=n == 0, stop=False)
41	    pe, _, act = k.pipe_semaphores()
42	    keys = {(act, m + 1): [hid[m], banks[m]] for m in range(HTILES)}
43	    keys |= {(pe, HTILES): [w[1], w[3], t[f"wan.h2_{last}"]], (act, HTILES): [*keys[act, HTILES], bias]}
44	    with k.tc.tile_critical(name="wan_up", done=keys):
45	        for m, ps in enumerate(banks):
46	            accumulate(k.nc, ps[:], pairs(last, m), start=False).then_inc(pe, 1)
47	            k.nc.scalar.wait_ge(pe, m + 1)
48	            out = hid[m][0:HTILE, :]
49	            k.nc.scalar.activation(out, ps[:], ACT.Gelu_apprx_tanh, bias=bias[:, m : m + 1]).then_inc(act, 1)
50	def residual(k):
51	    nc, t = k.nc, k.live
52	    gate, x3, tmp = t["wan.gate5"], t["wan.x3"], k.sbuf("wan.last")
~~~

Does docs/trainium-docs/programming-models/02-tile.md say that Tile adds no waits of its own between instructions inside a critical section, so that the count alone would order engines there?

~~~text
$ grep -rnE '(critical|section).*(wait|order|depend|sync)' docs/trainium-docs/programming-models/02-tile.md
(library or docs, not printed)
~~~

Line 118 of 02-tile.md answers the question: a critical section gets no waits of Tile between its instructions, so line 47 of src/wan/mlp.py orders the activation of line 49 behind line 46 within the body. Does the kernel fail without that wait, and in which way?

Line 47 of src/wan/mlp.py holds the activation of bank m until the matmuls of the last piece, wan.h2_3, have raised pe to m + 1. The change leaves three pieces summed before the section and the fourth inside it, where no wait of Tile stands between one instruction of the body and another. Without the wait, the scalar engine can read a bank while the tensor engine still adds to it, so the race detector should report a PSUM read that nothing orders with the matmul writes. All counts named in done are still reached, so no deadlock is expected.

~~~diff
--- a/src/wan/mlp.py
+++ b/src/wan/mlp.py
@@ -44,7 +44,6 @@
     with k.tc.tile_critical(name="wan_up", done=keys):
         for m, ps in enumerate(banks):
             accumulate(k.nc, ps[:], pairs(last, m), start=False).then_inc(pe, 1)
-            k.nc.scalar.wait_ge(pe, m + 1)
             out = hid[m][0:HTILE, :]
             k.nc.scalar.activation(out, ps[:], ACT.Gelu_apprx_tanh, bias=bias[:, m : m + 1]).then_inc(act, 1)
 def residual(k):
~~~

A data race: the run likely stops with RaceCondition on a PSUM bank of kind five, between a matmul of wan_up at line 46 and the Gelu activation at line 49 of src/wan/mlp.py.

~~~text
tile_stack_loftr_wavlm_wan.py: 47 modules, 2223 lines
E   concourse.bass_interp.WorkerFailure: Worker process crashed during simulation: 1 (exit code 1), 2 (exit code 1), 3 (exit code 1), 4 (exit code 1), 5 (exit code 1), 6 (exit code 1), 7 (exit code 1), 8 (exit code 1)
E   Worker 1 raised RuntimeError: Attempt to read from psum tensor ps_five_2972 but that data is in the middle of an accumulation group.
E   caused by RuntimeError: in instruction I-3015: OpDebugInfo(OpDebugInfoData { op_name: None, tensorizer_id: None, filename: Some("tile_stack_loftr_wavlm_wan.py"), lineno: Some(1680), bass_funcname: Some("wan_mlp__up"), kernel_name: Some("test_tile_stack_loftr_wavlm_wan:timed_kernel/wan.up"), 
E   (The other workers' errors are in this exception's `raised`, and on stderr.)
1 failed
~~~

## Why

In `up` of src/wan/mlp.py, the changed kernel sums three pieces of `wan.h2` into its banks with stop=False and adds `wan.h2_3` inside the critical section `wan_up`. There the scalar engine's wait for `pe` to reach m + 1 stands between the `wan.h2_3` matmuls of bank m and its Gelu activation. With that wait the kernel passed; without it, worker 1 stopped in `wan_mlp__up` on a read of `ps_five_2972` in the middle of an accumulation group. The runs do not isolate the moved `gate5` and `bias_rows`, the load gates or the merged `wan_down` pipe.

The try slipped in expecting a RaceCondition: the printed error is a RuntimeError on an open accumulation group.

To carry away: in `wan_up`, the two versions with a `pe` wait ahead of each bank's activation passed, and the changed kernel without that wait failed.

Read before the verdict: src/schedule.py:1-80, src/common/stream.py:1-80, src/common/arena.py:1-80, src/common/exchange.py:1-80, src/wan/mlp.py:1-80, src/common/halves.py:1-80, src/wan/mod.py:1-75, src/wan/out.py:1-80, src/wan/cross.py:1-80, docs/trainium-docs/programming-models/02-tile.md:196-262, src/wan/plan.py:5-84.
